# Will this change to a Trainium2 kernel pass its check?

The kernel runs 4 model parts in a row (moonenc, mixerb, ret350, qwenmoe) on the 8 cores of one Trainium2 chip. It is written with Tile and Bass and kept as a source tree under src/, which a build step joins into one file. The check builds it, runs it in the instruction-level simulator with the race detector on, and compares the outputs with a reference. The source before the change passes.

## The change

~~~diff
--- a/src/qwenmoe/out_proj.py
+++ b/src/qwenmoe/out_proj.py
@@ -10,14 +10,13 @@
         pairs = [(mix[:, c // 2, c % 2, u::BLOCKS], k.buf("qw.wo")[:, c, :]) for c in range(OC)]
         accumulate(nc, ps[:], pairs)
         nc.vector.tensor_tensor(y[:, u], k.buf("qw.xcols")[:, u], ps[:], op=ALU.add)
-    rank0.send(k, every[:].rearrange("p r f -> r p f"), y[:].rearrange("p u c -> p (u c)"), every[:])
-    own = every[:, 0, :].rearrange("p (u c) -> p u c", u=BLOCKS)
-    nc.gpsimd.tensor_copy(own, y[:])
+        slots = every[:, u, :].rearrange("p (r c) -> r p c", r=CORES)
+        rank0.send(k, slots, y[:, u], every[:, u, :])
+        nc.scalar.copy(slots[0], y[:, u])
 def store(k):
-    every = k.buf("qw.yall")[:].rearrange("p s (u c) -> u p s c", u=BLOCKS)
-    out = k.outs[3].rearrange("(r a u) (s c) -> u (r a) s c", r=CORES, a=BLOCK, s=CORES)
+    every, out = k.buf("qw.yall"), k.outs[3].rearrange("(r a u) n -> u (r a) n", r=CORES, a=BLOCK)
     def emit():
         for u, queue in enumerate((k.nc.sync, k.nc.scalar)):
-            queue.dma_start(out=out[u], in_=every[u])
+            queue.dma_start(out=out[u], in_=every[:, u, :])
     rank0.on_rank0(k, [ENGINE.SP, ENGINE.Activation], emit)
 
--- a/src/qwenmoe/plan.py
+++ b/src/qwenmoe/plan.py
@@ -34,7 +34,7 @@
         Buf("qw.mixT", (128, HEADS, TOKENS), BF16, "qw.attn", "qw.out"),
         Buf("qw.mixall", (128, CORES, HEADS, TOKENS), BF16, "rt.core", "qw.out"),
         Buf("qw.y", (128, BLOCKS, COLS), BF16, "qw.out", "qw.out"),
-        Buf("qw.yall", (128, CORES, BLOCKS * COLS), BF16, "rt.core", "end"),
+        Buf("qw.yall", (128, BLOCKS, CORES * COLS), BF16, "rt.core", "end"),
     ]
 def groups(ins):
     g = lambda name: ins["qwenmoe_" + name]
--- a/src/schedule.py
+++ b/src/schedule.py
@@ -24,7 +24,7 @@
 def steps(k, ins, outs):
     nc = k.nc
     every = [nc.dram_tensor(f"y{i}all", [CORES, rows, n], BF16)[:, :, :] for i, (rows, n) in enumerate(((80, 416), (80, 768), (64, 1024)))]
-    meet = lambda *names, also=(): k.exchange.meet([*(k.buf(n)[:] for n in names), *also], len(names) + len(also))
+    meet = lambda *names, also=(), more=0: k.exchange.meet([*(k.buf(n)[:] for n in names), *also], len(names) + len(also) + more)
     send = lambda i: rank0.send(k, every[i], k.buf(f"y{i}")[:], every[i])
     store = lambda i, first, blocks: rank0.store_rows(k, outs[i], every[i], k.buf(f"y{i}")[:], first, blocks)
     def setup():
@@ -59,7 +59,7 @@
     out["mx.chan"] = [lambda: channel_mlp.emit(k), lambda: store(0, 0, 5)]
     out["rt.norm"] = [lambda: ret_norm.emit(k), ret_fold]
     out["rt.qkvg"] = [lambda: qkvg.emit(k), lambda: hand_over.tokens_first(k, k.buf("y1")[:], k.buf("y1T")[:], 6, nc.scalar.copy)]
-    out["rt.core"] = [lambda: retention.emit(k), lambda: send(1), lambda: meet("qw.hT", "qw.xcols", "qw.mixall", "qw.yall", also=[every[2]])]
+    out["rt.core"] = [lambda: retention.emit(k), lambda: send(1), lambda: meet("qw.hT", "qw.xcols", "qw.mixall", "qw.yall", also=[every[2]], more=1)]
     out["rt.out"] = [lambda: gate.emit(k), lambda: ret_out.emit(k), lambda: store(1, 0, 5)]
     out["rt.mlp"] = [lambda: ret_mlp.up(k), lambda: qwen_start.tables(k), lambda: qwen_start.mask(k), qwen_fold, lambda: ret_mlp.down(k)]
     out["qw.norm"] = [lambda: qwen_norm.emit(k)]
~~~

## Review

The diff makes qwenmoe/out_proj.py send twice through rank0.send, once per block u, and adds more=1 to one meet call. Where are rank0.send, meet and the tiles qw.yall and qw.y defined and used across src/?

~~~text
$ grep -rnE 'rank0|meet\(|def meet|qw\.yall|qw\.y"|qw\.mixall|exchange\b' src
src/qwenmoe/norm.py:13:    k.exchange.gather(k.buf("qw.hT")[:].rearrange("p r c t -> p r (c t)"), mine[:].rearrange("p c t -> p (c t)"), "R p f -> S p R f")
src/qwenmoe/norm.py:19:    k.exchange.scatter(k.buf("qw.xcols")[:], x2[:], "R (u a) (S c) -> S (R a) u c", a=BLOCK)
src/qwenmoe/plan.py:35:        Buf("qw.mixall", (128, CORES, HEADS, TOKENS), BF16, "rt.core", "qw.out"),
src/qwenmoe/plan.py:36:        Buf("qw.y", (128, BLOCKS, COLS), BF16, "qw.out", "qw.out"),
src/qwenmoe/plan.py:37:        Buf("qw.yall", (128, CORES, BLOCKS * COLS), BF16, "rt.core", "end"),
src/qwenmoe/attention.py:37:    k.exchange.gather(k.buf("qw.mixall")[:].rearrange("p r h t -> p r (h t)"), flat("qw.mixT"), "R p f -> S p R f")
src/qwenmoe/out_proj.py:1:from src.common import rank0
src/qwenmoe/out_proj.py:7:    nc, mix, y, every = k.nc, k.buf("qw.mixall"), k.buf("qw.y"), k.buf("qw.yall")
src/qwenmoe/out_proj.py:13:    rank0.send(k, every[:].rearrange("p r f -> r p f"), y[:].rearrange("p u c -> p (u c)"), every[:])
src/qwenmoe/out_proj.py:17:    every = k.buf("qw.yall")[:].rearrange("p s (u c) -> u p s c", u=BLOCKS)
src/qwenmoe/out_proj.py:22:    rank0.on_rank0(k, [ENGINE.SP, ENGINE.Activation], emit)
src/mixerb/norm.py:15:    k.exchange.scatter(k.buf("mx.hch")[:], h16[:], "R (m a) (S c) -> S (R a) m c", a=BLOCK)
src/mixerb/token_mix.py:23:    k.exchange.scatter(k.buf("mx.tmall")[:], tm[:], "R p S c -> S p R c")
src/schedule.py:1:from src.common import consts, hand_over, rank0, vectors
src/schedule.py:27:    meet = lambda *names, also=(): k.exchange.meet([*(k.buf(n)[:] for n in names), *also], len(names) + len(also))
src/schedule.py:28:    send = lambda i: rank0.send(k, every[i], k.buf(f"y{i}")[:], every[i])
src/schedule.py:29:    store = lambda i, first, blocks: rank0.store_rows(k, outs[i], every[i], k.buf(f"y{i}")[:], first, blocks)
src/schedule.py:34:        meet("m0.all", "m0.mix")
src/schedule.py:53:    out["m0.attn"] += [lambda: meet("m1.all", "m1.mix")]
src/schedule.py:55:    out["m1.attn"] += [lambda: ret_start.fade(k), lambda: meet("mx.hch", "mx.tmall", also=[every[0]])]
src/schedule.py:57:    out["mx.tok"] = [lambda: token_mix.emit(k), lambda: send(0), lambda: meet("rt.hT", "rt.sgall", "rt.mixall", also=[every[1]])]
src/schedule.py:62:    out["rt.core"] = [lambda: retention.emit(k), lambda: send(1), lambda: meet("qw.hT", "qw.xcols", "qw.mixall", "qw.yall", also=[every[2]])]
src/schedule.py:82:    k.exchange.leave()
src/ret350/norm.py:15:    k.exchange.gather(k.buf("rt.hT")[:].rearrange(flat, a=16), mine[:].rearrange("p a c u -> p (a c u)"), "R p f -> S p R f")
src/ret350/retention.py:25:    k.exchange.scatter(k.buf("rt.mixall")[:], mix[:], "R (S a) u c -> S (u a) R c")
src/ret350/qkvg.py:25:    k.exchange.scatter(k.buf("rt.sgall")[:], sg[:], "R (S a) u c -> S (u a) R c")
src/common/rank0.py:12:    cc, arrived = k.exchange.cc, k.exchange.free.pop(0)
src/common/rank0.py:21:def on_rank0(k, engines, emit):
src/common/rank0.py:31:    on_rank0(k, [ENGINE.Pool], emit)
src/common/stream.py:52:            self.tc.add_manual_dep(section, self.held_by.ins.name, info, reason="weights wait for the exchange")
src/common/exchange.py:5:    def meet(self, outs, sems):
src/common/kernel.py:2:from src.common.exchange import Exchange
src/common/kernel.py:9:        self.exchange = Exchange(tc)
src/moonenc/attention.py:64:    k.exchange.scatter(k.buf(p + "mix")[:], mine[:], "R (S a) m e -> S (m a) R e", a=BLOCK)
src/moonenc/qkv.py:14:    k.exchange.scatter(k.buf(p + "all")[:].rearrange("p m j e -> p m (j e)"), qkv[:].rearrange("t h j e -> t (h j e)"), "R (m a) (S f) -> S (R a) m f", a=BLOCK)
~~~

The grep shows rank0.send popping k.exchange.free in rank0.py line 12, and Exchange.meet at exchange.py line 5. How does meet obtain semaphores, and how are they taken and waited for?

~~~text
$ cat -n src/common/exchange.py | sed -n '1,60p'
1	from src.common.base import ALL_CORES
2	class Exchange:
3	    def __init__(self, tc):
4	        self.tc, self.block = tc, None
5	    def meet(self, outs, sems):
6	        self.leave()
7	        self.block = self.tc.collective(replica_groups=ALL_CORES, shared_outs=list(outs), sems=sems)
8	        self.cc = self.block.__enter__()
9	        self.free = list(self.cc.sems)
10	    def leave(self):
11	        if self.block is not None:
12	            self.block.__exit__(None, None, None)
13	            self.block = None
14	    def _send(self, out, src, sizes, **pattern):
15	        arrived = self.free.pop(0)
16	        inc = self.cc.remote_dma_broadcast_einops(out, src, remote_sem=arrived, sizes=sizes, **pattern)
17	        self.cc.wait_inc(arrived, inc, acquire=[out])
18	    def gather(self, out, src, pattern, **sizes):
19	        self._send(out, src, sizes, repeat=pattern)
20	    def scatter(self, out, src, pattern, **sizes):
21	        self._send(out, src, sizes, rearrange=pattern)
~~~

The grep shows rank0.send around line 12 and on_rank0 at line 21 of rank0.py. What does send increment, who waits, and which tile does it declare as written?

~~~text
$ cat -n src/common/rank0.py | sed -n '1,40p'
1	from concourse.libnrt import ArmIdentity
2	from concourse.replica_groups import get_dma_mask_from_physical
3	from src.common.base import CORES, ENGINE
4	from src.common.tokens import block_rows, every_row
5	NODE = 128
6	HOME = {ArmIdentity(i, n=NODE).logical: ArmIdentity(i, n=NODE).pa for i in range(NODE)}
7	def route(arm):
8	    rank = arm.logical % CORES
9	    home = HOME[arm.logical - rank]
10	    return rank, home, get_dma_mask_from_physical(arm.pa.phys, home.phys)
11	def send(k, slots, mine, every):
12	    cc, arrived = k.exchange.cc, k.exchange.free.pop(0)
13	    masks = [route(ArmIdentity(i, n=NODE))[2] for i in range(NODE) if ArmIdentity(i, n=NODE).logical in range(1, CORES)]
14	    total = sum(m.bit_count() for m in masks)
15	    for arm in k.tc.SwitchCoreId([ENGINE.Pool], n=NODE):
16	        rank, home, mask = route(arm)
17	        if rank:
18	            cc.remote_dma(slots[rank], mine, remote_sem=arrived, pid=home.pnc, routing_id=home.rid, dma_engine_mask=mask)
19	        else:
20	            cc.wait_inc(arrived, total, acquire=[every])
21	def on_rank0(k, engines, emit):
22	    for arm in k.tc.SwitchCoreId(engines, n=NODE):
23	        if arm.logical % CORES == 0:
24	            emit()
25	def store_rows(k, out, every, mine, first_token, blocks):
26	    def emit():
27	        for m in range(blocks):
28	            rows = every_row(out, m, first_token)
29	            k.nc.gpsimd.dma_start(out=rows[1:], in_=every[1:, block_rows(m)])
30	            k.nc.gpsimd.dma_start(out=rows[0], in_=mine[block_rows(m)])
31	    on_rank0(k, [ENGINE.Pool], emit)
~~~

The two files show that each send pops one semaphore from k.exchange.free, that rank 0's Pool arm calls wait_inc with acquire on the given region, and that the other ranks' Pool arms call remote_dma. In schedule.py, which sends follow the meet of line 62, in which order, and when does leave run?

~~~text
$ cat -n src/schedule.py | sed -n '22,84p'
22	    shared = consts.bufs("setup", "end") + vectors.bufs("m0.attn", "qw.qkv") + hand
23	    return shared + moon_plan.bufs() + mixer_plan.bufs() + ret_plan.bufs() + qwen_plan.bufs()
24	def steps(k, ins, outs):
25	    nc = k.nc
26	    every = [nc.dram_tensor(f"y{i}all", [CORES, rows, n], BF16)[:, :, :] for i, (rows, n) in enumerate(((80, 416), (80, 768), (64, 1024)))]
27	    meet = lambda *names, also=(): k.exchange.meet([*(k.buf(n)[:] for n in names), *also], len(names) + len(also))
28	    send = lambda i: rank0.send(k, every[i], k.buf(f"y{i}")[:], every[i])
29	    store = lambda i, first, blocks: rank0.store_rows(k, outs[i], every[i], k.buf(f"y{i}")[:], first, blocks)
30	    def setup():
31	        k.table(LOG_EXP)
32	        moon_start.load_rows(k)
33	        consts.make(k)
34	        meet("m0.all", "m0.mix")
35	        moon_start.pads(k)
36	    def late_setup():
37	        mixer_start.load_rows(k)
38	        vectors.make(k, 5)
39	        ret_start.tables(k)
40	        mixer_start.reorder(k)
41	    def ret_fold():
42	        for _ in fold(k, k.buf("rt.w"), k.buf("rt.raw"), vectors.columns(k, "ret350_g_a"), 6, 2, [k.buf("rt.fold")[:]]):
43	            pass
44	    def qwen_fold():
45	        work = [k.buf("qw.fold")[:, i] for i in range(2)]
46	        for _ in fold(k, k.buf("qw.w"), k.buf("qw.raw"), vectors.columns(k, "qwenmoe_g_a"), 8, 8, work):
47	            pass
48	    out = {"setup": [setup]}
49	    for i in range(2):
50	        for s, f in (("qkv", qkv.emit), ("attn", attention.emit), ("out", out_proj.emit), ("mlp", mlp.emit)):
51	            out[f"m{i}.{s}"] = [lambda f=f, i=i: f(k, i)]
52	    out["m0.qkv"] += [lambda: moon_start.tables(k), lambda: ret_start.gaps(k), lambda: consts.make_late(k)]
53	    out["m0.attn"] += [lambda: meet("m1.all", "m1.mix")]
54	    out["m1.qkv"] += [late_setup]
55	    out["m1.attn"] += [lambda: ret_start.fade(k), lambda: meet("mx.hch", "mx.tmall", also=[every[0]])]
56	    out["mx.norm"] = [lambda: norm.emit(k)]
57	    out["mx.tok"] = [lambda: token_mix.emit(k), lambda: send(0), lambda: meet("rt.hT", "rt.sgall", "rt.mixall", also=[every[1]])]
58	    out["mx.cnorm"] = [lambda: channel_norm.emit(k)]
59	    out["mx.chan"] = [lambda: channel_mlp.emit(k), lambda: store(0, 0, 5)]
60	    out["rt.norm"] = [lambda: ret_norm.emit(k), ret_fold]
61	    out["rt.qkvg"] = [lambda: qkvg.emit(k), lambda: hand_over.tokens_first(k, k.buf("y1")[:], k.buf("y1T")[:], 6, nc.scalar.copy)]
62	    out["rt.core"] = [lambda: retention.emit(k), lambda: send(1), lambda: meet("qw.hT", "qw.xcols", "qw.mixall", "qw.yall", also=[every[2]])]
63	    out["rt.out"] = [lambda: gate.emit(k), lambda: ret_out.emit(k), lambda: store(1, 0, 5)]
64	    out["rt.mlp"] = [lambda: ret_mlp.up(k), lambda: qwen_start.tables(k), lambda: qwen_start.mask(k), qwen_fold, lambda: ret_mlp.down(k)]
65	    out["qw.norm"] = [lambda: qwen_norm.emit(k)]
66	    out["qw.qkv"] = [lambda: hand_over.tokens_first(k, k.buf("y2")[:], k.buf("y2T")[:], 3, nc.scalar.copy), lambda: qwen_qkv.emit(k), lambda: qwen_norm.residual(k)]
67	    out["qw.attn"] = [lambda: send(2), lambda: qwen_attention.emit(k), lambda: store(2, 128, 4)]
68	    out["qw.out"] = [lambda: qwen_out.emit(k), lambda: qwen_out.store(k)]
69	    return out
70	def run(tc, stack, ins, outs):
71	    arena = Arena(tc, stack, all_bufs(), STAGES)
72	    groups = moon_plan.groups(ins) + [Group("m0.attn", vectors.loads(ins))] + mixer_plan.groups(ins) + ret_plan.groups(ins) + qwen_plan.groups(ins)
73	    k = Kernel(tc, ins, outs, arena, Stream(tc, arena, groups))
74	    todo = steps(k, ins, outs)
75	    stack.enter_context(tc.manual_schedule(engines=ORDERED))
76	    for stage in STAGES:
77	        arena.enter(stage)
78	        with tc.nc.named_scope(stage):
79	            for step in todo.get(stage, ()):
80	                step()
81	            k.stream.pump(stage)
82	    k.exchange.leave()
~~~

Schedule.py lines 62 to 68 list norm gather, residual scatter, send(2), the attention gather and qwen_out.emit after that meet, with leave at line 82. In out_proj.py, which engine writes y and in what loop structure, and what does store read on which queues?

~~~text
$ cat -n src/qwenmoe/out_proj.py | sed -n '1,23p'
1	from src.common import rank0
2	from src.common.base import ALU, CORES, ENGINE, F32
3	from src.common.matmul import accumulate
4	from src.common.tokens import BLOCK
5	from src.qwenmoe.config import BLOCKS, COLS, OC
6	def emit(k):
7	    nc, mix, y, every = k.nc, k.buf("qw.mixall"), k.buf("qw.y"), k.buf("qw.yall")
8	    for u in range(BLOCKS):
9	        ps = k.bank(2 + u, (128, COLS), F32)
10	        pairs = [(mix[:, c // 2, c % 2, u::BLOCKS], k.buf("qw.wo")[:, c, :]) for c in range(OC)]
11	        accumulate(nc, ps[:], pairs)
12	        nc.vector.tensor_tensor(y[:, u], k.buf("qw.xcols")[:, u], ps[:], op=ALU.add)
13	    rank0.send(k, every[:].rearrange("p r f -> r p f"), y[:].rearrange("p u c -> p (u c)"), every[:])
14	    own = every[:, 0, :].rearrange("p (u c) -> p u c", u=BLOCKS)
15	    nc.gpsimd.tensor_copy(own, y[:])
16	def store(k):
17	    every = k.buf("qw.yall")[:].rearrange("p s (u c) -> u p s c", u=BLOCKS)
18	    out = k.outs[3].rearrange("(r a u) (s c) -> u (r a) s c", r=CORES, a=BLOCK, s=CORES)
19	    def emit():
20	        for u, queue in enumerate((k.nc.sync, k.nc.scalar)):
21	            queue.dma_start(out=out[u], in_=every[u])
22	    rank0.on_rank0(k, [ENGINE.SP, ENGINE.Activation], emit)
~~~

The six users are the norm gather, the residual scatter, send(2), the attention gather and the two sends, so the count of six fits. Hazards now open: semaphore supply and reuse, the arrival total for smaller transfers, Activation's copy against the acquire and the store. Where does the library define collective, remote_dma and wait_inc?

~~~text
$ grep -rnE 'def (collective|remote_dma|wait_inc|remote_dma_broadcast_einops|SwitchCoreId|__exit__|__enter__|manual_schedule)\b|shared_outs|remote_sem|class .*Collective' lib/concourse
(library or docs, not printed)
~~~

The last grep, cut at 40 of 311 lines, did not show where Tile's collective, remote_dma or wait_inc are defined; it pointed to bass.py, tile_rust.pyi and custom_comms files. What do the documentation pages say about a collective block's sems, shared_outs, acquire and remote_dma?

~~~text
$ grep -rnE 'shared_outs|wait_inc|acquire|remote_dma\(|tc\.collective' docs
(library or docs, not printed)
~~~

The docs grep pointed to docs/trainium-docs/programming-models/02-tile.md lines 87 to 120 and 328 to 329, which speak of shared_outs and of where to trace a wait_inc. Where are Tile's collective methods and their contracts, including sems limits?

~~~text
$ grep -rnE 'def (remote_dma|wait_inc|collective|SwitchCoreId|sems)\b|acquire *[:=]|sems: int|len\(sems\)' lib/concourse/tile_rust.pyi
(nothing)
~~~

The stub tile_rust.pyi holds none of those method names, so the last lines did not show the contracts. Where does lib/concourse/tile.py hold wait_inc, collective and remote_dma?

~~~text
$ grep -rnE 'def (wait_inc|remote_dma|collective|SwitchCoreId)|acquire=|sems: (int|list|tuple)|range\(sems\)' lib/concourse/tile.py
(library or docs, not printed)
~~~

The grep pointed to tile.py: wait_inc at line 727, remote_dma at 1108, collective_fits at 2027, collective at 2266. For the semaphore-supply hazard, what limit does collective put on sems, and what orders entry after earlier holders of the semaphores?

~~~text
$ cat -n lib/concourse/tile.py | sed -n '2266,2345p'
(library or docs, not printed)
~~~

Those lines show that collective takes the next sems slots from a ring of the context; the ring's length and the ordering of a reused slot are not in them. Does src/ set the ring's length where the context is created, which engines are in ORDERED, and what are BLOCKS, COLS and the dtype of qw.xcols?

~~~text
$ grep -rnE 'TileContext|collective|ORDERED *=|_sems|ALL_CORES *=|BLOCKS *=|BLOCKS,.*=|COLS *=|COLS,.*=|^CORES|CORES,.*= |wo"|xcols", \(|STAGES *=|def bank|ENGINE *=' src
src/qwenmoe/config.py:1:TOKENS, ROWS, BLOCKS = 256, 32, 2
src/qwenmoe/config.py:4:COLS = HEADS * HEAD
src/qwenmoe/plan.py:5:STAGES = ["qw.norm", "qw.qkv", "qw.attn", "qw.out"]
src/qwenmoe/plan.py:15:        Buf("qw.wo", (128, OC, COLS), BF16, OUT, "qw.out"),
src/qwenmoe/plan.py:25:        Buf("qw.xcols", (128, BLOCKS, COLS), BF16, "rt.core", "qw.out"),
src/qwenmoe/plan.py:49:        Group(OUT, [Load("qw.wo", whole, rows(g("w_o")))]),
src/qwenmoe/attention.py:3:BLOCKS = ((0, 0), (1, 0), (1, 1))
src/qwenmoe/out_proj.py:10:        pairs = [(mix[:, c // 2, c % 2, u::BLOCKS], k.buf("qw.wo")[:, c, :]) for c in range(OC)]
src/mixerb/plan.py:7:STAGES = ["mx.norm", "mx.tok", "mx.cnorm", "mx.chan"]
src/schedule.py:11:STAGES = ["setup", *moon_plan.STAGES, *mixer_plan.STAGES, *ret_plan.STAGES, *qwen_plan.STAGES, "end"]
src/schedule.py:13:ORDERED = {ENGINE.PE, ENGINE.Activation, ENGINE.DVE, ENGINE.Pool, ENGINE.SP}
src/ret350/config.py:1:TOKENS, FIRST, ROWS, BLOCKS = 512, 128, 64, 4
src/ret350/plan.py:6:STAGES = ["rt.norm", "rt.qkvg", "rt.core", "rt.out", "rt.mlp"]
src/ret350/plan.py:45:        Buf("rt.wo", (128, OC, WIDTH), BF16, OUT[0][0], "rt.out"),
src/ret350/plan.py:64:        *(Group(stage, chunks("rt.wo", rows(g("w_o")), slice(a, b))) for stage, a, b in OUT),
src/ret350/out_proj.py:7:    mlp.down(k, ps, k.buf("rt.yT")[:], k.buf("rt.wo"))
src/common/tokens.py:4:BLOCKS = ROWS // BLOCK
src/common/base.py:4:ENGINE = mybir.EngineType
src/common/base.py:5:CORES = 8
src/common/base.py:6:ALL_CORES = [list(range(CORES))]
src/common/arena.py:53:    def bank(self, first, shape, dtype):
src/common/exchange.py:7:        self.block = self.tc.collective(replica_groups=ALL_CORES, shared_outs=list(outs), sems=sems)
src/common/kernel.py:12:    def bank(self, first, shape, dtype):
src/moonenc/plan.py:8:STAGES = [f"m{i}.{s}" for i in range(LAYERS) for s in PARTS]
src/moonenc/plan.py:23:            Buf(p + "wo", (KP, KC, WIDTH), BF16, start, p + "out"),
src/moonenc/plan.py:61:            Group(s, [Load(p + "wo", whole, rows(g("w_o", i))), Load(p + "gm", whole, gain(g("g_m", i)))]),
src/moonenc/attention.py:63:    nc.vector.tensor_tensor(mine[:], a.mix[:, :, 0:HEAD], r[:].unsqueeze(2).to_broadcast([128, BLOCKS, HEAD]), op=ALU.mult)
src/moonenc/out_proj.py:13:    accumulate(nc, y[:], [(mixT[:, c, :], k.buf(p + "wo")[:, c, :]) for c in range(KC)])
~~~

The grep showed no ring length set in src/: exchange.py line 7 passes only groups, shared_outs and sems; ORDERED holds five engines: PE, Activation, DVE, Pool and SP. For the remaining semaphore hazard, does the body of _collective_alloc refuse six slots, and how does it order a reused slot against its earlier wait?

~~~text
$ cat -n lib/concourse/tile.py | sed -n '2345,2424p'
(library or docs, not printed)
~~~

The last lines showed that _collective_alloc takes the slots through take_collective_slots, and, by a comment, that the ready signal waits for arrivals announced earlier on those slots and on the slots of the previous collective for the same key, except those which that collective settled. They did not show the ring's length. Does the check confirm a pass, with that length and the order of Activation's copy behind the acquire still open?

## Verdict

1. The change splits one send of qw.y into two, one per u, makes qw.yall block-major, moves rank 0's own copy from Pool to Activation and gives the meet one more semaphore.
2. Semaphore count: schedule.py 62-68, qwenmoe/norm.py 13 and 19 and attention.py 37 give two gathers, one scatter and send(2), so four pops; two sends make six. Five plus more=1 is six. exchange.py 15 and rank0.py 12 pop a separate slot each, so neither arrival count can satisfy the other wait.
3. Slot reuse: tile.py 2422-2424 says that the ready signal waits for arrivals announced earlier on the slots taken, and on those that belong to the previous collective with the same key, except those which that collective settled. The ring's length was not read; this stays open, and a refusal is unlikely.
4. Values: slot r at u holds columns r*COLS onward of block u; the output is (r a) rows by n columns, so the new store matches the old (s c) order.
5. Memory: remote writes go to slots 1-7 and Activation writes slot 0, so they are disjoint. The entry of the meet still lists qw.yall. Rank 0 names every[:, u, :] in the acquire of its wait_inc (rank0.py 20); the copy and the store follow in program order, and Tile likely adds the waits between engines. That was not read and stays open.
6. Blocking: rank 0 announces the arrivals for u=0 before those for u=1, and the other ranks only send in their arms (rank0.py 17-20), so no cycle appears. The weightiest risk is step 5, likely ordered: the kernel passes.

Forecast: passes.

## The check

~~~text
tile_stack_moonenc_mixerb_ret350_qwenmoe.py: 49 modules, 1267 lines
Relative error of output 0 in the simulator: 4.235e-03
Relative error of output 1 in the simulator: 5.104e-03
Relative error of output 2 in the simulator: 7.579e-03
Relative error of output 3 in the simulator: 8.299e-03
1 passed
~~~

## What the pass rests on

The check passed with relative error 8.299e-03 on output 3, so the open points came out well. tile.py line 2361 says that each separately awaited set needs its own slot. What does wait_inc at line 727 do when the same slot is awaited twice, and who waits after it?

~~~text
$ cat -n lib/concourse/tile.py | sed -n '727,806p'
(library or docs, not printed)
~~~

The docstring shows that a wait_inc on one of the block's own slots, without block_collective, executes nothing itself, and that what this core later reads or writes in the acquired buffers waits for the arrivals. Two announcements on one slot likely add up. Does the run fail, and with which message, if both sends of out_proj.py use the slot at index 4 of the block's semaphores?

The added semaphore gives blocks u=0 and u=1 of qw.yall their own arrival counts. The patch below makes both sends count on one slot. Rank 0's copy and store of block 0 then wait for the first total, which a fast peer's arrivals for u=1 can help to reach while a slow peer's arrivals for u=0 are still missing. Nothing at rank 0 holds back a peer's second send. The race detector should report a semaphore race on that wait, or a data race on block 0.

~~~diff
--- a/src/qwenmoe/out_proj.py
+++ b/src/qwenmoe/out_proj.py
@@ -11,6 +11,7 @@
         accumulate(nc, ps[:], pairs)
         nc.vector.tensor_tensor(y[:, u], k.buf("qw.xcols")[:, u], ps[:], op=ALU.add)
         slots = every[:, u, :].rearrange("p (r c) -> r p c", r=CORES)
+        k.exchange.free = [k.exchange.cc.sems[4]]
         rank0.send(k, slots, y[:, u], every[:, u, :])
         nc.scalar.copy(slots[0], y[:, u])
 def store(k):
~~~

The build should succeed and the run should end with a SemaphoreRace from the race detector on the slot that both sends share, likely raised on rank 0, which is worker 1.

~~~text
tile_stack_moonenc_mixerb_ret350_qwenmoe.py: 49 modules, 1268 lines
E   concourse.bass_interp.WorkerRaceCondition: Worker process crashed during simulation: 1 (exit code 1)
E   Worker 1 raised bass_rust.SemaphoreRace: SP (I-12970) waits for semaphore $114 collective_7_88 >= 96, which can be met by core 7 (I-3421) (incremented it to 24), core 6 (I-3420) (incremented it to 32), core 5 (I-3423) (incremented it to 40), core 3 (I-3427) (incremented it to 56), core 4 (I-3422) (incremented it to 64), core 2 (I-3426) (incremented it to 80), core 1 (I-3425) (incremented it to 96) and also by core 7 (I-3569) (incremented it to 104), core 6 (I-3568) (incremented it to 112), core 3 (I-3575) (incremented it to 128), core 5 (I-3571) (incremented it to 136), core 4 (I-3570) (incremented it to 144), core 2 (I-3574) (incremented it to 160), core 1 (I-3573) (incremented it to 176): on hardware the wait may pass after either.
1 failed
~~~

## Why

The change sends qw.y in two halves, one per u. Each rank0.send pops its own semaphore (rank0.py line 12), and more=1 in schedule.py supplies the sixth for the block's six transfers. The changed kernel passed. When out_proj.py was made to use the semaphore at index 4 for both sends, the race detector raised SemaphoreRace on worker 1: SP's wait for collective_7_88 >= 96 could be met by the first listed increments of cores 1 to 7 and also by their second ones. The runs do not isolate how Activation's copy into slot 0 is ordered behind the acquire of every[:, u, :].

In these runs, the sends of qw.y held where each separately awaited set of arrivals had its own semaphore, and failed where two sets shared one.

Read before the verdict: src/common/exchange.py:1-60, src/common/rank0.py:1-40, src/schedule.py:22-84, src/qwenmoe/out_proj.py:1-23, lib/concourse/tile.py:2266-2345, lib/concourse/tile.py:2345-2424.
